# Will this change to a Trainium2 kernel pass its check?

The kernel runs 3 model parts in a row (qwen306, citri, f5) on the 8 cores of one Trainium2 chip. It is written with Tile and Bass and kept as a source tree under src/, which a build step joins into one file. The check builds it, runs it in the instruction-level simulator with the race detector on, and compares the outputs with a reference. The source before the change passes.

## The change

~~~diff
--- a/src/citri/config.py
+++ b/src/citri/config.py
@@ -7,6 +7,6 @@
 B_AT = (74, 72)
 POSITIONS = 640
 EPS = 1e-6
-WARM = {"halo": 10, "square": 4, "power": 4, "norm": 7, "gate": 9}
+WARM = {"halo": 10, "square": 4, "power": 4, "norm": 7, "gate": (5, 6)}
 EDGE = 52
 
--- a/src/citri/gate.py
+++ b/src/citri/gate.py
@@ -2,8 +2,8 @@
 from src.common.exchange import exchange
 from src.common.order import Section
 from src.common.warm import warm
+from src.f5 import setup as f5
 from src.citri.config import COLS, CT, POSITIONS, WARM
-from src.citri.halo import blank_outside
 from src.qwen306.mlp import collect
 ALU, ACT, AX = mybir.AluOpType, mybir.ActivationFunctionType, mybir.AxisListType
 def gate(k, b, fill):
@@ -27,7 +27,8 @@
         for i in range(CT):
             m = nc.tensor.matmul(ar.bank(7)[:, 8 + i : 9 + i], w.t[0:96, 576 + 128 * i : 704 + 128 * i], t["z16"][0:96, :], start=True, stop=True)
         last = s.pe(m)
-        warm(k, s, WARM["gate"], 4)
+        mod = f5.modulate(k, s, 5, None) if b == 0 else None
+        warm(k, s, WARM["gate"][b], 4)
         s.dve.need(last)
         ex = m = s.dve(nc.vector.tensor_tensor(out=t["gate"][:], in0=ar.bank(7)[:, 8:14], in1=c.span(f"b_ex{b}"), op=ALU.add))
         s.act.need(m)
@@ -38,11 +39,12 @@
         for fine in (False, True) if b == 0 else (False,):
             for i in range(CT):
                 x = t["xc0"][:, i, 2 : 2 + n] if b == 0 else t["x1"][:, i, 2 : 2 + n]
-                out = t["x1"][:, i, 0:n] if fine else t["xc1"][:, i, 0:n] if b == 0 else t["y1T"][:, i, :]
+                out = t["x1"][:, i, 0:n] if fine else t[f"xc1{i}"][:, 0:n] if b == 0 else t["y1T"][:, i, :]
                 x1 = s.dve(nc.vector.scalar_tensor_tensor(out=out, in0=t["yb"][:, i, 0:n], scalar=t["gate"][:, i : i + 1], in1=x, op0=ALU.mult, op1=ALU.add))
-            if b == 0 and not fine:
-                conv_in = blank_outside(k, s, x1)
-                s.ends_at(conv_in, t["xc1"])
+                if b == 0 and not fine:
+                    s.ends_at(x1, t[f"xc1{i}"])
+        if b == 0:
+            s.ends_at(f5.keep(k, s, 5, mod), ar.psum[2])
         k.stream.free(s, f"cse{b}", last)
         s.ends_at(ex, ar.psum[3])
         s.ends_at(x1, *(t[x] for x in ("pool", "pool16", "lsh", "z16", "gate", "yb", "x1")), c.cols[1], c.cols[2])
--- a/src/citri/halo.py
+++ b/src/citri/halo.py
@@ -5,6 +5,7 @@
         m = s.dve(k.nc.vector.memset(k.t["eA"][:, slot, :], 0.0))
     s.ends_at(m, k.t["eA"])
     s.ends_at(s.dve(k.nc.vector.memset(k.t["eS"][:], 1.0)), k.t["eS"])
+    s.ends_at(s.dve(k.nc.vector.memset(k.t["sq"][:], 0.0)), k.t["sq"])
 def edges(k):
     nc, q, t = k.nc, k.q, k.t
     k.pid = nc.vector.partition_id()
@@ -30,9 +31,9 @@
     nc, t = k.nc, k.t
     s.dve.need(ready)
     for c0, slot in ((0, 0), (90, 10)):
-        x = t["xc1"][:, :, c0 : c0 + 2]
+        y = t["yb"][:, :, c0 : c0 + 2]
         flag = t["eA"][:, bass.ds(k.pid + slot, 1), 48:49].to_broadcast([128, 6, 2])
-        m = s.dve(nc.vector.tensor_tensor(out=x, in0=x, in1=flag, op=k.alu.mult))
+        m = s.dve(nc.vector.tensor_tensor(out=y, in0=y, in1=flag, op=k.alu.mult))
     s.ends_at(m, t["eA"])
     return m
 
--- a/src/citri/mix.py
+++ b/src/citri/mix.py
@@ -5,7 +5,7 @@
 from src.common.warm import warm
 from src.f5 import setup as f5
 from src.citri.config import A_AT, B_AT, C, COLS, CT, EPS, HT, TAPS, WARM
-from src.citri.halo import own_columns
+from src.citri.halo import blank_outside, own_columns
 ALU, ACT, AX = mybir.AluOpType, mybir.ActivationFunctionType, mybir.AxisListType
 BACK = 1024.0 / C
 def diagonals(k, s, b, part):
@@ -21,7 +21,8 @@
         x.all_gather(*sums, *mod)
 def block(k, b, fill):
     nc, t, c, ar = k.nc, k.t, k.consts, k.arena
-    n, xc, dg = COLS[b], k.t[f"xc{b}"], k.t[f"dg{b}"]
+    n, dg = COLS[b], k.t[f"dg{b}"]
+    xc = [t[f"xc1{i}"] for i in range(CT)] if b else [t["xc0"][:, i, :] for i in range(CT)]
     cols = lambda name: t[name][:, :, 0:n]
     part3 = lambda bank: bank[:, 0 : 3 * n].rearrange("p (k n) -> p k n", k=3)
     tap = c.where[f"taps{b}"][1]
@@ -36,7 +37,7 @@
         for i in range(CT):
             acc = part3(ar.bank(i // 3))[:, i % 3, :]
             for j in range(TAPS):
-                m = nc.tensor.matmul(acc, dg[:, j * CT + i, :], xc[:, i, j : j + n], start=j == 0, stop=j == TAPS - 1)
+                m = nc.tensor.matmul(acc, dg[:, j * CT + i, :], xc[i][:, j : j + n], start=j == 0, stop=j == TAPS - 1)
             if i % 3 == 2:
                 s.act.need(s.pe(m))
                 u.append(s.act(nc.scalar.copy(cols("uf")[:, i - 2 : i + 1, :], part3(ar.bank(i // 3)))))
@@ -44,23 +45,18 @@
         for i in range(CT):
             for j in range(TAPS):
                 col = c.cols16[:, tap + j * CT + i : tap + j * CT + i + 1].to_broadcast([128, 128])
-                m = nc.tensor.matmul(mean, col, xc[:, i, j : j + n], start=i + j == 0, stop=i == CT - 1 and j == TAPS - 1)
+                m = nc.tensor.matmul(mean, col, xc[i][:, j : j + n], start=i + j == 0, stop=i == CT - 1 and j == TAPS - 1)
         conv = s.pe(m)
         warm(k, s, WARM["square"], 4)
         s.dve.need(conv, *u)
-        m = s.dve(nc.vector.tensor_scalar(out=t["nrm"][:, 0, 0:n], in0=mean, scalar1=1.0 / C, scalar2=None, op0=ALU.mult))
-        s.dve.need(m)
         cen, sq = [], []
         for g in range(2):
-            x = cols("uf")[:, 3 * g : 3 * g + 3, :]
-            cen.append(s.dve(nc.vector.tensor_tensor(out=cols("cen")[:, 3 * g : 3 * g + 3, :], in0=x, in1=t["nrm"][:, 0:1, 0:n].to_broadcast([128, 3, n]), op=ALU.subtract)))
+            x, wide = cols("uf")[:, 3 * g : 3 * g + 3, :], mean.unsqueeze(1).to_broadcast([128, 3, n])
+            cen.append(s.dve(nc.vector.scalar_tensor_tensor(out=cols("cen")[:, 3 * g : 3 * g + 3, :], in0=wide, scalar=-1.0 / C, in1=x, op0=ALU.mult, op1=ALU.add)))
             s.act.need(cen[g])
             sq.append(s.act(nc.scalar.activation(cols("sq")[:, 3 * g : 3 * g + 3, :], cols("cen")[:, 3 * g : 3 * g + 3, :], ACT.Square)))
-        wide, spread = spread_rstd(k, s, [t["sq"][:, i, 0:n] for i in range(CT)], [sq[i // 3] for i in range(CT)], n, BACK, EPS, 3, t["rs"], t["diag"], WARM["power"], 4)
-        if b:
-            mod = f5.modulate(k, s, 7, f5.silu_cond(k, s))
-        else:
-            warm(k, s, WARM["norm"], 4)
+        wide, spread = spread_rstd(k, s, [t["sq"][:, i, :] for i in range(CT)], [sq[i // 3] for i in range(CT)], n, BACK, EPS, 3, t["rs"], t["diag"], WARM["power"], 4)
+        warm(k, s, WARM["norm"], 4)
         s.dve.need(spread, cen[1])
         m = s.dve(nc.vector.tensor_tensor(out=cols("nrm"), in0=cols("cen"), in1=wide.unsqueeze(1).to_broadcast([128, CT, n]), op=ALU.mult))
         s.ends_at(m, ar.psum[1])
@@ -73,8 +69,6 @@
                 h.append(s.act(nc.scalar.activation(out, x, ACT.Identity, bias=bias, scale=gain)))
             else:
                 h.append(s.dve(nc.vector.tensor_scalar(out=out, in0=x, scalar1=gain, scalar2=bias, op0=ALU.mult, op1=ALU.add)))
-        if b:
-            f5.keep(k, s, 7, mod)
         gelu, sums = [], []
         for g in range(3):
             item, loaded = k.stream.use(s, f"cup{b}{g}")
@@ -115,10 +109,13 @@
                 s.act.need(last)
                 for j in range(i - 2, i + 1):
                     yb = s.act(nc.scalar.activation(t["yb"][:, j, 0:n], part3(ar.bank(j // 3))[:, j % 3, :], ACT.Identity, bias=c.col(f"b_down{b}", j)))
+        yb = blank_outside(k, s, yb) if b == 0 else yb
+        if b == 0:
+            f5.silu_cond(k, s)
         for j in range(3):
             k.stream.free(s, f"cup{b}{j}", gelu[j])
             k.stream.free(s, f"cdown{b}{j}", last)
-        s.ends_at(conv, xc, dg, c.cols16)
+        s.ends_at(conv, *(xc if b else [t["xc0"]]), dg, c.cols16)
         s.ends_at(cen[1], t["uf"])
         s.ends_at(m_up, t["cen"], t["nrm"])
         s.ends_at(spread, t["sq"])
--- a/src/citri/plan.py
+++ b/src/citri/plan.py
@@ -4,12 +4,12 @@
     "dg0": (53760, [P, 30, 128], BF16),
     "dg1": (61440, [P, 30, 128], BF16),
     "xc0": (4096, [P, 6, 96], BF16),
-    "xc1": (5248, [P, 6, 96], BF16),
+    **{f"xc1{i}": (5248 + 192 * i, [P, 96], BF16) for i in range(6)},
     "eS": (6400, [P, 2, EDGE], BF16),
     "eA": (6624, [P, 18, EDGE], BF16),
     "uf": (8576, [P, 6, 92], F32),
     "cen": (10784, [P, 6, 92], F32),
-    "sq": (12992, [P, 6, 92], BF16),
+    "sq": (35328, [P, 6, 128], BF16),
     "nrm": (14112, [P, 6, 92], F32),
     "h": (70144, [P, 6, 92], BF16),
     "hid": (71264, [P, 12, 92], BF16),
--- a/src/common/attend.py
+++ b/src/common/attend.py
@@ -1,9 +1,9 @@
 from src.common.softmax import RowStats, exp_rows, normalize
 class Attention:
-    def __init__(self, k, s, keys, tensors, stats, scores, collect, room=None, ahead=lambda u: True):
+    def __init__(self, k, s, keys, tensors, stats, scores, collect, room=None, ahead=lambda u: True, dve_brings=lambda t: False):
         self.k, self.s, self.keys = k, s, keys
         self.prob, self.probT, self.v, self.stat = (tensors[n] for n in ("prob", "probT", "V", "stat"))
-        self.emit, self.collect, self.room, self.ahead = scores, collect, room or self.pairs, ahead
+        self.emit, self.collect, self.room, self.ahead, self.dve_brings = scores, collect, room or self.pairs, ahead, dve_brings
         self.rows = RowStats(self.stat[:, stats:], 2 * len(keys))
         self.score, self.exp, self.norm, self.turned, self.back, self.mixed, self.out, self.acc = ({} for _ in range(8))
     def p(self, u):
@@ -34,7 +34,7 @@
     def bring(self, t):
         nc, s, self.back[t] = self.k.nc, self.s, []
         for b in range(0, self.keys[t], 4):
-            on_dve = b == 0 and self.keys[t] > 5
+            on_dve = b == 0 and self.dve_brings(t)
             mover = s.dve if on_dve else s.act
             mover.need(self.chunks[b // 4], self.mixed.get(t - 2))
             end = min(b + 4, self.keys[t])
--- a/src/common/exchange.py
+++ b/src/common/exchange.py
@@ -12,9 +12,9 @@
     def all_to_all(self, pairs, pattern):
         inc = sum(self.cc.remote_dma_broadcast_einops(out, src, remote_sem=self.sem, rearrange=pattern) for out, src in pairs)
         self.cc.wait_inc(self.sem, inc, acquire=[out for out, _ in pairs])
-    def all_gather(self, *moves):
+    def all_gather(self, *moves, hold=False):
         inc = sum(self.cc.remote_dma_broadcast_einops(out, src, remote_sem=self.sem, repeat=pattern) for out, src, pattern in moves)
-        self.cc.wait_inc(self.sem, inc, acquire=[out for out, _, _ in moves])
+        self.cc.wait_inc(self.sem, inc, acquire=[out for out, _, _ in moves], block_collective=hold)
     def arms(self):
         for arm in self.k.tc.SwitchCoreId([mybir.EngineType.Pool]):
             rank, me = arm.logical % 8, arm.pa.phys
--- a/src/common/norm.py
+++ b/src/common/norm.py
@@ -8,13 +8,13 @@
     return s.pe(m)
 def spread_rstd(k, s, squares, ready, n, back, eps, bank, rs, diag, idle=0, spare=None):
     nc, c = k.nc, k.consts
-    var, wide = k.arena.bank(bank)[0:n, 0:1], k.arena.bank(bank)[:, 0:n]
+    sums, wide = k.arena.bank(bank)[0 : squares[0].shape[1], 0:1], k.arena.bank(bank)[:, 0:n]
     for i, t in enumerate(squares):
         s.pe.need(ready[i])
-        m = nc.tensor.matmul(var, t, c.ones[:, 0:1], start=i == 0, stop=i == len(squares) - 1)
+        m = nc.tensor.matmul(sums, t, c.ones[:, 0:1], start=i == 0, stop=i == len(squares) - 1)
     s.dve.need(s.pe(m))
     warm(k, s, idle, spare)
-    m = s.dve(nc.vector.tensor_scalar(out=rs[0:n, :], in0=var, scalar1=back, scalar2=eps, op0=ALU.mult, op1=ALU.add))
+    m = s.dve(nc.vector.tensor_scalar(out=rs[0:n, :], in0=sums[0:n, :], scalar1=back, scalar2=eps, op0=ALU.mult, op1=ALU.add))
     s.pool.need(m)
     m = s.pool(nc.gpsimd.tensor_tensor(out=rs[0:n, :], in0=rs[0:n, :], in1=c.minus_half[0:n, :], op=ALU.pow))
     s.dve.need(m)
--- a/src/f5/attention.py
+++ b/src/f5/attention.py
@@ -23,15 +23,15 @@
     warm(k, s, WARM["gather"], 7)
     w = item.t[:].rearrange("p (k n) -> p k n", k=KT)
     s.pe.need(loaded)
-    biased = []
-    for j, (bias, scale) in enumerate(((c.span("f5_b_q"), 1.0), (f["bk8"][:], SCALE), (c.span("f5_b_v"), 1.0))):
+    biased, out = [], []
+    def project(j, bias, scale):
         for kk in range(KT):
             m = nc.tensor.matmul(ar.bank(j), w[:, kk, 128 * j : 128 * j + 128], f["hA"][:, :, kk, :], start=kk == 0, stop=kk == KT - 1)
-        last = s.pe(m)
-        s.act.need(last)
+        m = s.pe(m)
+        s.act.need(m)
         biased.append(s.act(nc.scalar.activation(f["qb"][:, j, :], ar.bank(j), ACT.Identity, bias=bias, scale=scale)))
-    out = []
-    for j in range(2):
+        return m
+    def rope(j):
         s.pe.need(biased[j])
         m = s.pe(nc.tensor.matmul(ar.bank(3 + j), f["turn"][:], f["qb"][:, j, :], start=True, stop=True))
         s.dve.need(biased[j])
@@ -40,6 +40,11 @@
         b = s.dve(nc.vector.tensor_tensor(out=f["t2"][:, j, :], in0=ar.bank(3 + j), in1=f["sinT"][:], op=ALU.mult))
         s.dve.need(a, b)
         out.append(s.dve(nc.vector.tensor_tensor(out=f["qkT"][:, j, :], in0=f["t1"][:, j, :], in1=f["t2"][:, j, :], op=ALU.add)))
+    project(0, c.span("f5_b_q"), 1.0)
+    project(1, f["bk8"][:], SCALE)
+    rope(0)
+    last = project(2, c.span("f5_b_v"), 1.0)
+    rope(1)
     s.pe.need(biased[2])
     for i in range(QT):
         m = nc.tensor.transpose(ar.bank16(5)[:, 128 * i : 128 * i + 128], f["qb"][:, 2, 128 * i : 128 * i + 128], c.ident[:])
@@ -64,7 +69,7 @@
                 dst = f["mS"][h : h + 64, 2 * t : 2 * t + 2, :].rearrange("p s t -> p (s t)")
                 m = s.act(nc.scalar.copy(dst, acc[h : h + 64, 2 * h : 2 * h + 128]))
             return m
-        a = Attention(k, s, [QT] * QT, f, 0, scores, collect)
+        a = Attention(k, s, [QT] * QT, f, 0, scores, collect, dve_brings=lambda t: t % 2 == 0)
         for _ in a.run():
             pass
         s.ends_at(a.score[7], f["qkT"])
--- a/src/f5/config.py
+++ b/src/f5/config.py
@@ -4,7 +4,7 @@
 HID, HT = 2048, 16
 EPS = 1e-6
 SCALE = 0.125
-WARM = {"square": 6, "power": 4, "norm": 8, "gather": 14, "mix": 10}
+WARM = {"square": 6, "power": 4, "norm": 8, "gather": 20, "mix": 12}
 SHIFT_A, SCALE_A, GATE_A, SHIFT_M, SCALE_M, GATE_M = range(6)
 def source(i):
     return i % 6
--- a/src/f5/mlp.py
+++ b/src/f5/mlp.py
@@ -51,25 +51,28 @@
         downs = [k.stream.use(s, f"fdown{j}") for j in range(4)]
         s.dve.need(xb)
         turned = []
+        def rows_out(half):
+            s.pe.need(turned[half])
+            rows = ar.bank16(half)[0:64, 0:512]
+            for i in range(4):
+                m = nc.tensor.transpose(rows[:, 128 * i : 128 * i + 128], f["y2T"][:, 4 * half + i, :], c.ident[:])
+            s.act.need(s.pe(m))
+            m = s.act(nc.scalar.copy(f[f"y2n{half}"][:], rows))
+            s.ends_at(m, f[f"y2n{half}"], f["y2T"], ar.psum[0])
         for i in range(KT):
             for kk in range(HT):
                 s.pe.need(downs[kk // 4][1])
                 w = downs[kk // 4][0].t[:].rearrange("p (k n) -> p k n", k=4)[:, kk % 4, 128 * i : 128 * i + 128]
                 m = nc.tensor.matmul(tile(ar.bank(6 + i // 4), i % 4), w, f["hid"][:, kk, :], start=kk == 0, stop=kk == HT - 1)
+            if i == 5:
+                rows_out(0)
             if i % 4 == 3:
                 last = s.pe(m)
                 s.dve.need(last)
                 for j in range(i - 3, i + 1):
                     y = s.dve(nc.vector.scalar_tensor_tensor(out=f["y2T"][:, j, :], in0=tile(ar.bank(6 + j // 4), j % 4), scalar=gate(GATE_M, j), in1=f["xb"][:, j, :], op0=ALU.mult, op1=ALU.add))
                 turned.append(y)
-        for half in range(2):
-            s.pe.need(turned[half])
-            rows = ar.bank16(half)[0:64, 0:512]
-            for i in range(4):
-                m = nc.tensor.transpose(rows[:, 128 * i : 128 * i + 128], f["y2T"][:, 4 * half + i, :], c.ident[:])
-            s.act.need(s.pe(m))
-            out = s.act(nc.scalar.copy(f[f"y2n{half}"][:], rows))
-            s.ends_at(out, f[f"y2n{half}"])
+        rows_out(1)
         for j in range(4):
             k.stream.free(s, f"fup{j}", up)
             k.stream.free(s, f"fdown{j}", last)
@@ -77,7 +80,7 @@
         s.ends_at(x16[-1], f["x16"])
         s.ends_at(up, f["h2"], c.rows[2])
         s.ends_at(last, f["hid"])
-        s.ends_at(out, f["y2T"], ar.psum[3], ar.psum[2], ar.psum[0], c.ident)
+        s.ends_at(y, ar.psum[3], ar.psum[2], c.ident)
 def store(k):
     nc, f, out = k.nc, k.f, k.outs[2]
     with k.tc.If(nc.sync.partition_id() == 0):
--- a/src/f5/norm.py
+++ b/src/f5/norm.py
@@ -10,9 +10,8 @@
     mean = mean_over_width(k, s, acc, [x16[:, i % tiles, :] for i in range(KT)], ready)
     warm(k, s, WARM["square"], 4)
     s.dve.need(mean)
-    m = s.dve(nc.vector.tensor_scalar(out=f["diag"][:], in0=acc, scalar1=1.0, scalar2=None, op0=ALU.mult))
-    s.dve.need(m)
-    cen = s.dve(nc.vector.tensor_tensor(out=cols("cen"), in0=x, in1=f["diag"][:].unsqueeze(1).to_broadcast([128, tiles, 64]), op=ALU.subtract))
+    wide = acc.unsqueeze(1).to_broadcast([128, tiles, 64])
+    cen = s.dve(nc.vector.scalar_tensor_tensor(out=cols("cen"), in0=wide, scalar=-1.0, in1=x, op0=ALU.mult, op1=ALU.add))
     s.act.need(cen)
     sq = s.act(nc.scalar.activation(cols("sq"), cols("cen"), ACT.Square))
     wide, m = spread_rstd(k, s, [f["sq"][:, i % tiles, :] for i in range(KT)], [sq] * KT, 64, 1.0, EPS, bank + 1, f["rs"], f["dg"], WARM["power"], 4)
@@ -28,7 +27,7 @@
             h.append(s.act(nc.scalar.activation(out[:, i, :], nrm, ACT.Identity, bias=bias, scale=gain)))
         else:
             h.append(s.dve(nc.vector.tensor_scalar(out=out[:, i, :], in0=nrm, scalar1=gain, scalar2=bias, op0=ALU.mult, op1=ALU.add)))
-    s.ends_at(m, f["cen"], f["sq"], f["diag"], ar.psum[bank // 2])
+    s.ends_at(m, f["cen"], f["sq"], ar.psum[bank // 2])
     s.dve.need(h[-1])
     return h
 
--- a/src/f5/plan.py
+++ b/src/f5/plan.py
@@ -27,7 +27,6 @@
     "t2": (61440, [P, 2, 512], BF16),
     "qkT": (63488, [P, 2, 512], BF16),
     "V": (65536, [P, 4, 128], BF16),
-    "diag": (66560, [P, 64], F32),
     "dg": (70912, [P, 64], F32),
     "prob": (20480, [P, 2, 2, 512], BF16),
     "probT": (24576, [P, 2, 1024], BF16),
--- a/src/f5/setup.py
+++ b/src/f5/setup.py
@@ -36,8 +36,7 @@
     s.dve.need(m)
     m = s.dve(nc.vector.tensor_scalar(out=f["sc16"][:], in0=f["th"][:], scalar1=0.5, scalar2=None, op0=ALU.mult))
     bk = s.dve(nc.vector.tensor_scalar(out=f["bk8"][:], in0=k.consts.span("f5_b_k"), scalar1=SCALE, scalar2=None, op0=ALU.mult))
-    s.ends_at(bk, f["th"], f["bk8"])
-    return m
+    s.ends_at(bk, f["th"], f["bk8"], f["sc16"], k.consts.cols[2])
 def modulate(k, s, bank, ready):
     f = k.f
     s.pe.need(ready)
--- a/src/qwen306/attention.py
+++ b/src/qwen306/attention.py
@@ -29,7 +29,7 @@
             if u < 2 * EARLY:
                 return ar.bank(7 * (u % 2)), (keys, a.exp.get(u - 2), x.ev_t[7])
             return ar.psum[u % 2], (keys, a.exp.get(u - 2), a.exp.get(u - 3), x.ev_r[7], x.ev_q[7])
-        a = Attention(k, s, [i + 1 for i in ORDER], q, 64, scores, collect, room, lambda u: u < 2 * EARLY or 7 in x.ev_r)
+        a = Attention(k, s, [i + 1 for i in ORDER], q, 64, scores, collect, room, lambda u: u < 2 * EARLY or 7 in x.ev_r, lambda t: ORDER[t] > 4)
         units = a.run()
         for t in range(STEPS):
             if t >= STEPS - 2:
--- a/src/schedule.py
+++ b/src/schedule.py
@@ -51,7 +51,7 @@
     f = k.f
     with exchange(k, f["hA"][:]) as x:
         f5_attention.enter(k)
-        x.all_gather((f["hA"][:].rearrange("p r k t -> p r (k t)"), f["hS"][:].rearrange("p k t -> p (k t)"), "R p f -> S p R f"))
+        x.all_gather((f["hA"][:].rearrange("p r k t -> p r (k t)"), f["hS"][:].rearrange("p k t -> p (k t)"), "R p f -> S p R f"), hold=True)
     citri_gate.turn_out(k)
     with exchange(k, f["mA"][:]) as x:
         f5_attention.attention(k)
~~~

## Review

The change touches plans, gate, mix, halo, norm, exchange and setup. Question: in what order does the schedule run the blocks and exchanges that the change touches?

~~~text
$ cat -n src/schedule.py | sed -n '1,65p'
1	from src.citri import gate as citri_gate
2	from src.citri import halo
3	from src.citri import plan as cplan
4	from src.citri.mix import mix
5	from src.common.arena import KEEP
6	from src.common.exchange import exchange
7	from src.f5 import attention as f5_attention
8	from src.f5 import mlp as f5_mlp
9	from src.f5 import plan as fplan
10	from src.qwen306 import mlp as qmlp
11	from src.qwen306 import plan as qplan
12	from src.qwen306.attention import attention
13	from src.qwen306.oproj import own_x
14	from src.qwen306.start import start, turn_vectors, vectors
15	def plans(k):
16	    plan = k.arena.plan
17	    k.q = plan(qplan.TABLE, "q") | plan(qplan.IN_RING, "q", 0)
18	    k.t = plan(cplan.TABLE, "c") | plan(cplan.IN_RING, "c", 0)
19	    k.f = plan(fplan.TABLE, "f") | plan(fplan.KEPT, "f", KEEP)
20	    k.stream.plan(qplan.loads(k.ins))
21	    k.stream.plan(cplan.loads(k.ins), cplan.ELSEWHERE)
22	    k.stream.plan(fplan.loads(k.ins))
23	def run(k):
24	    plans(k)
25	    qwen(k)
26	    citri(k)
27	    f5(k)
28	def qwen(k):
29	    q = k.q
30	    start(k)
31	    own_x(k)
32	    k.stream.fill("down2")
33	    vectors(k)
34	    halves = [tuple(q[n][:, h].rearrange("p r h t -> p r (h t)") for n in ("mixA", "mixS")) for h in range(2)]
35	    with exchange(k, q["mixA"][:]) as x:
36	        attention(k)
37	        x.all_to_all(halves, "R p S f -> S p R f")
38	    turn_vectors(k)
39	    qmlp.own_pass(k)
40	    qmlp.partner_pass(k)
41	    with exchange(k, k.t["eA"][:]) as x:
42	        qmlp.finish(k)
43	        halo.edges(k)
44	        halo.gather(k, x)
45	def citri(k):
46	    mix(k, 0, "fup1")
47	    citri_gate.gate(k, 0, "fdown1")
48	    mix(k, 1, None)
49	    citri_gate.gate(k, 1, "fdown3")
50	def f5(k):
51	    f = k.f
52	    with exchange(k, f["hA"][:]) as x:
53	        f5_attention.enter(k)
54	        x.all_gather((f["hA"][:].rearrange("p r k t -> p r (k t)"), f["hS"][:].rearrange("p k t -> p (k t)"), "R p f -> S p R f"))
55	    citri_gate.turn_out(k)
56	    with exchange(k, f["mA"][:]) as x:
57	        f5_attention.attention(k)
58	        qmlp.store(k)
59	        citri_gate.store(k)
60	        x.all_to_all([(f["mA"][:], f["mS"][:])], "R p S t -> S p R t")
61	    halves = [(f[f"y2all{i}"][:], f[f"y2n{i}"][:]) for i in range(2)]
62	    with exchange(k, *(out for out, _ in halves), stream="out", sems=2) as x:
63	        f5_mlp.mlp(k)
64	        x.to_zero(*halves)
65	    f5_mlp.store(k)
~~~

Question: where do lines 1 to 66 of src/citri/gate.py open sections, issue matmuls into PSUM and end the uses of their tiles?

~~~text
$ cat -n src/citri/gate.py | sed -n '1,66p'
1	from concourse import mybir
2	from src.common.exchange import exchange
3	from src.common.order import Section
4	from src.common.warm import warm
5	from src.citri.config import COLS, CT, POSITIONS, WARM
6	from src.citri.halo import blank_outside
7	from src.qwen306.mlp import collect
8	ALU, ACT, AX = mybir.AluOpType, mybir.ActivationFunctionType, mybir.AxisListType
9	def gate(k, b, fill):
10	    nc, q, t, c, ar = k.nc, k.q, k.t, k.consts, k.arena
11	    n = COLS[b]
12	    with Section(k, f"citri_gate{b}") as s:
13	        total = m = s.dve(nc.vector.tensor_reduce(out=t["pool"][:], in_=t["parts"][:].rearrange("p r f -> p f r"), axis=AX.X, op=ALU.add))
14	        s.sp.need(m)
15	        k.stream.pump(s, fill)
16	        s.dve.need(m)
17	        m = s.dve(nc.vector.scalar_tensor_tensor(out=t["pool16"][:], in0=t["pool"][:], scalar=1.0 / POSITIONS, in1=c.span(f"b_down{b}"), op0=ALU.mult, op1=ALU.add))
18	        half = s.dve(nc.vector.tensor_scalar(out=t["lsh"][:, b, :], in0=c.span(f"ls{b}"), scalar1=0.5, scalar2=None, op0=ALU.mult))
19	        w, _ = k.stream.use(s, f"cse{b}")
20	        s.pe.need(m)
21	        z = ar.bank(7)[0:96, 0:1]
22	        for i in range(CT):
23	            m = nc.tensor.matmul(z, w.t[:, 96 * i : 96 * i + 96], t["pool16"][:, i : i + 1], start=i == 0, stop=i == CT - 1)
24	        s.dve.need(s.pe(m))
25	        m = s.dve(nc.vector.tensor_scalar(out=t["z16"][0:96, :], in0=z, scalar1=c.col(f"b_sq{b}")[0:96, :], scalar2=0.0, op0=ALU.add, op1=ALU.max))
26	        s.pe.need(m)
27	        for i in range(CT):
28	            m = nc.tensor.matmul(ar.bank(7)[:, 8 + i : 9 + i], w.t[0:96, 576 + 128 * i : 704 + 128 * i], t["z16"][0:96, :], start=True, stop=True)
29	        last = s.pe(m)
30	        warm(k, s, WARM["gate"], 4)
31	        s.dve.need(last)
32	        ex = m = s.dve(nc.vector.tensor_tensor(out=t["gate"][:], in0=ar.bank(7)[:, 8:14], in1=c.span(f"b_ex{b}"), op=ALU.add))
33	        s.act.need(m)
34	        m = s.act(nc.scalar.activation(t["gate"][:], t["gate"][:], ACT.Tanh, scale=0.5))
35	        s.dve.need(m, half)
36	        m = s.dve(nc.vector.scalar_tensor_tensor(out=t["gate"][:], in0=t["gate"][:], scalar=1.0, in1=t["lsh"][:, b, :], op0=ALU.add, op1=ALU.mult))
37	        s.dve.need(m)
38	        for fine in (False, True) if b == 0 else (False,):
39	            for i in range(CT):
40	                x = t["xc0"][:, i, 2 : 2 + n] if b == 0 else t["x1"][:, i, 2 : 2 + n]
41	                out = t["x1"][:, i, 0:n] if fine else t["xc1"][:, i, 0:n] if b == 0 else t["y1T"][:, i, :]
42	                x1 = s.dve(nc.vector.scalar_tensor_tensor(out=out, in0=t["yb"][:, i, 0:n], scalar=t["gate"][:, i : i + 1], in1=x, op0=ALU.mult, op1=ALU.add))
43	            if b == 0 and not fine:
44	                conv_in = blank_outside(k, s, x1)
45	                s.ends_at(conv_in, t["xc1"])
46	        k.stream.free(s, f"cse{b}", last)
47	        s.ends_at(ex, ar.psum[3])
48	        s.ends_at(x1, *(t[x] for x in ("pool", "pool16", "lsh", "z16", "gate", "yb", "x1")), c.cols[1], c.cols[2])
49	        s.ends_at(x1, t["y1T"] if b else t["xc0"])
50	        s.ends_at(total, t["parts"])
51	def turn_out(k):
52	    nc, t, c, ar = k.nc, k.t, k.consts, k.arena
53	    with Section(k, "citri_out") as s:
54	        for i in range(CT):
55	            m = nc.tensor.transpose(ar.bank16(0)[0:88, 128 * i : 128 * i + 128], t["y1T"][:, i, :], c.ident[:])
56	        s.act.need(s.pe(m))
57	        m = s.act(nc.scalar.copy(t["y1all"][0:88, 0], ar.bank16(0)[0:88, 0:768]))
58	        s.ends_at(m, t["y1all"], t["y1T"], c.ident, ar.psum[0])
59	    collect(k)
60	    with exchange(k, t["y1all"][0:88], stream="out") as x:
61	        x.to_zero((t["y1all"][0:88], t["y1all"][0:88, 0]))
62	def store(k):
63	    nc, t, out = k.nc, k.t, k.outs[1]
64	    with k.tc.If(nc.sync.partition_id() == 0):
65	        for first, n, slot in ((0, 64, 0), (512, 16, 72)):
66	            nc.sync.dma_start(out=out[first : first + 8 * n, :].rearrange("(r t) d -> t r d", t=n), in_=t["y1all"][slot : slot + n])
~~~

Line 42 of src/citri/gate.py reads xc0 from column 2, and line 44 blanks after the sum. Question: which eA slots carry zeros and how does xc0 get its outer columns?

~~~text
$ cat -n src/citri/halo.py | sed -n '1,37p'
1	from concourse import bass
2	from src.common.order import Section
3	def blank_edges(k, s):
4	    for slot in (0, 17):
5	        m = s.dve(k.nc.vector.memset(k.t["eA"][:, slot, :], 0.0))
6	    s.ends_at(m, k.t["eA"])
7	    s.ends_at(s.dve(k.nc.vector.memset(k.t["eS"][:], 1.0)), k.t["eS"])
8	def edges(k):
9	    nc, q, t = k.nc, k.q, k.t
10	    k.pid = nc.vector.partition_id()
11	    with Section(k, "citri_edges") as s:
12	        for ab, (lo, hi) in enumerate(((0, 64), (64, 80))):
13	            ends = q["y0T"][:, 0:6, lo:hi].rearrange("p k (f t) -> p k f t", t=4)[:, :, :: (hi - lo) // 4 - 1, :]
14	            m = s.dve(nc.vector.tensor_copy(t["eS"][:, ab, 0:48].rearrange("p (f k t) -> p k f t", f=2, k=6), ends))
15	        s.ends_at(m, t["eS"], q["y0T"])
16	def gather(k, x):
17	    t = k.t
18	    x.all_gather((t["eA"][:, 1:17, :].rearrange("p (a r) x -> p a r x", a=2), t["eS"][:], "R p a x -> S p a R x"))
19	def own_columns(k, s):
20	    nc, q, t = k.nc, k.q, k.t
21	    xc = t["xc0"]
22	    nc.vector.tensor_copy(xc[:, :, 4:68], q["y0T"][:, 0:6, 0:64])
23	    nc.vector.tensor_copy(xc[:, :, 76:92], q["y0T"][:, 0:6, 64:80])
24	    for at, slot, last in ((0, 0, 1), (68, 2, 0), (72, 8, 1), (92, 10, 0)):
25	        src = t["eA"][:, bass.ds(k.pid + slot, 1), 24 * last : 24 * last + 24]
26	        m = s.dve(nc.vector.tensor_copy(xc[:, :, at : at + 4], src.rearrange("p o (k t) -> p (o k) t", k=6)))
27	    s.ends_at(m, xc, q["y0T"], t["eA"])
28	    return m
29	def blank_outside(k, s, ready):
30	    nc, t = k.nc, k.t
31	    s.dve.need(ready)
32	    for c0, slot in ((0, 0), (90, 10)):
33	        x = t["xc1"][:, :, c0 : c0 + 2]
34	        flag = t["eA"][:, bass.ds(k.pid + slot, 1), 48:49].to_broadcast([128, 6, 2])
35	        m = s.dve(nc.vector.tensor_tensor(out=x, in0=x, in1=flag, op=k.alu.mult))
36	    s.ends_at(m, t["eA"])
37	    return m
~~~

Question: which engine reads and writes each tile in lines 9 to 86 of src/citri/mix.py?

~~~text
$ cat -n src/citri/mix.py | sed -n '9,86p'
9	ALU, ACT, AX = mybir.AluOpType, mybir.ActivationFunctionType, mybir.AxisListType
10	BACK = 1024.0 / C
11	def diagonals(k, s, b, part):
12	    for i in range(10 * part, 10 * part + 10):
13	        m = s.dve(k.nc.vector.tensor_scalar(out=k.t[f"dg{b}"][:, i, :], in0=k.consts.ident[:], scalar1=k.consts.col(f"taps{b}", i), scalar2=None, op0=ALU.mult))
14	    s.ends_at(m, k.t[f"dg{b}"], k.consts.cols[1], k.consts.ident)
15	def mix(k, b, fill):
16	    t, f = k.t, k.f
17	    sums = [(t["parts"][:], t["part"][:], "R p f -> S p R f")]
18	    mod = [(f["mod"][:].rearrange("p (r f) -> p r f", r=8), f["modS"][:], "R p f -> S p R f")] if b else []
19	    with exchange(k, *(out for out, _, _ in sums + mod)) as x:
20	        block(k, b, fill)
21	        x.all_gather(*sums, *mod)
22	def block(k, b, fill):
23	    nc, t, c, ar = k.nc, k.t, k.consts, k.arena
24	    n, xc, dg = COLS[b], k.t[f"xc{b}"], k.t[f"dg{b}"]
25	    cols = lambda name: t[name][:, :, 0:n]
26	    part3 = lambda bank: bank[:, 0 : 3 * n].rearrange("p (k n) -> p k n", k=3)
27	    tap = c.where[f"taps{b}"][1]
28	    with Section(k, f"citri_mix{b}") as s:
29	        if b == 0:
30	            own = own_columns(k, s)
31	            warm(k, s, WARM["halo"], 4)
32	            s.pe.need(own)
33	            s.sp.need(own)
34	            k.stream.pump(s, fill)
35	        u = []
36	        for i in range(CT):
37	            acc = part3(ar.bank(i // 3))[:, i % 3, :]
38	            for j in range(TAPS):
39	                m = nc.tensor.matmul(acc, dg[:, j * CT + i, :], xc[:, i, j : j + n], start=j == 0, stop=j == TAPS - 1)
40	            if i % 3 == 2:
41	                s.act.need(s.pe(m))
42	                u.append(s.act(nc.scalar.copy(cols("uf")[:, i - 2 : i + 1, :], part3(ar.bank(i // 3)))))
43	        mean = ar.bank(2)[:, 0:n]
44	        for i in range(CT):
45	            for j in range(TAPS):
46	                col = c.cols16[:, tap + j * CT + i : tap + j * CT + i + 1].to_broadcast([128, 128])
47	                m = nc.tensor.matmul(mean, col, xc[:, i, j : j + n], start=i + j == 0, stop=i == CT - 1 and j == TAPS - 1)
48	        conv = s.pe(m)
49	        warm(k, s, WARM["square"], 4)
50	        s.dve.need(conv, *u)
51	        m = s.dve(nc.vector.tensor_scalar(out=t["nrm"][:, 0, 0:n], in0=mean, scalar1=1.0 / C, scalar2=None, op0=ALU.mult))
52	        s.dve.need(m)
53	        cen, sq = [], []
54	        for g in range(2):
55	            x = cols("uf")[:, 3 * g : 3 * g + 3, :]
56	            cen.append(s.dve(nc.vector.tensor_tensor(out=cols("cen")[:, 3 * g : 3 * g + 3, :], in0=x, in1=t["nrm"][:, 0:1, 0:n].to_broadcast([128, 3, n]), op=ALU.subtract)))
57	            s.act.need(cen[g])
58	            sq.append(s.act(nc.scalar.activation(cols("sq")[:, 3 * g : 3 * g + 3, :], cols("cen")[:, 3 * g : 3 * g + 3, :], ACT.Square)))
59	        wide, spread = spread_rstd(k, s, [t["sq"][:, i, 0:n] for i in range(CT)], [sq[i // 3] for i in range(CT)], n, BACK, EPS, 3, t["rs"], t["diag"], WARM["power"], 4)
60	        if b:
61	            mod = f5.modulate(k, s, 7, f5.silu_cond(k, s))
62	        else:
63	            warm(k, s, WARM["norm"], 4)
64	        s.dve.need(spread, cen[1])
65	        m = s.dve(nc.vector.tensor_tensor(out=cols("nrm"), in0=cols("cen"), in1=wide.unsqueeze(1).to_broadcast([128, CT, n]), op=ALU.mult))
66	        s.ends_at(m, ar.psum[1])
67	        s.dve.need(m)
68	        s.act.need(m)
69	        h = []
70	        for i in range(CT):
71	            x, out, gain, bias = t["nrm"][:, i, 0:n], t["h"][:, i, 0:n], c.col(f"g_a{b}", i), c.col(f"b_a{b}", i)
72	            if i % 2:
73	                h.append(s.act(nc.scalar.activation(out, x, ACT.Identity, bias=bias, scale=gain)))
74	            else:
75	                h.append(s.dve(nc.vector.tensor_scalar(out=out, in0=x, scalar1=gain, scalar2=bias, op0=ALU.mult, op1=ALU.add)))
76	        if b:
77	            f5.keep(k, s, 7, mod)
78	        gelu, sums = [], []
79	        for g in range(3):
80	            item, loaded = k.stream.use(s, f"cup{b}{g}")
81	            w = item.t[:, 0:3072].rearrange("p (k n) -> p k n", k=CT)
82	            s.pe.need(loaded)
83	            bank = ar.bank(4 + g)
84	            for i in range(4):
85	                acc = bank[:, n * i : n * i + n]
86	                for kk in range(CT):
~~~

Question: what do lines 86 to 129 of src/citri/mix.py wait for and end?

~~~text
$ cat -n src/citri/mix.py | sed -n '86,129p'
86	                for kk in range(CT):
87	                    s.pe.need(h[kk])
88	                    nc.tensor.matmul(acc, w[:, kk, 128 * i : 128 * i + 128], t["h"][:, kk, 0:n], start=kk == 0, stop=False)
89	                lhs, rhs = c.bias_row(f"b_up{b}", 4 * g + i, n)
90	                m = nc.tensor.matmul(acc, lhs, rhs, start=False, stop=True)
91	            m_up = s.pe(m)
92	            s.act.need(m_up)
93	            hid = t["hid"][:, 4 * g : 4 * g + 4, 0:n]
94	            gelu.append(s.act(nc.scalar.activation(hid, bank[:, 0 : 4 * n].rearrange("p (k n) -> p k n", k=4), ACT.Gelu_apprx_tanh)))
95	            s.dve.need(gelu[g])
96	            for e, (at, w0) in enumerate(((A_AT[b], 64), (B_AT[b], 16))):
97	                m = s.dve(nc.vector.tensor_reduce(out=t["sums"][:, e, 4 * g : 4 * g + 4], in_=hid[:, :, at : at + w0], axis=AX.X, op=ALU.add))
98	            sums.append(m)
99	        s.dve.need(*sums)
100	        m = s.dve(nc.vector.tensor_tensor(out=t["sums16"][:], in0=t["sums"][:, 0, :], in1=t["sums"][:, 1, :], op=ALU.add))
101	        downs = [k.stream.use(s, f"cdown{b}{j}") for j in range(3)]
102	        wd = [it.t[:, 0:3072].rearrange("p (k n) -> p k n", k=4) for it, _ in downs]
103	        s.pe.need(m, *[x for _, x in downs])
104	        for i in range(CT):
105	            for kk in range(HT):
106	                m = nc.tensor.matmul(ar.bank(7)[:, i : i + 1], wd[kk // 4][:, kk % 4, 128 * i : 128 * i + 128], t["sums16"][:, kk : kk + 1], start=kk == 0, stop=kk == HT - 1)
107	        s.dve.need(s.pe(m))
108	        part = s.dve(nc.vector.tensor_copy(t["part"][:], ar.bank(7)[:, 0:CT]))
109	        for i in range(CT):
110	            acc = part3(ar.bank(i // 3))[:, i % 3, :]
111	            for kk in range(HT):
112	                m = nc.tensor.matmul(acc, wd[kk // 4][:, kk % 4, 128 * i : 128 * i + 128], t["hid"][:, kk, 0:n], start=kk == 0, stop=kk == HT - 1)
113	            if i % 3 == 2:
114	                last = s.pe(m)
115	                s.act.need(last)
116	                for j in range(i - 2, i + 1):
117	                    yb = s.act(nc.scalar.activation(t["yb"][:, j, 0:n], part3(ar.bank(j // 3))[:, j % 3, :], ACT.Identity, bias=c.col(f"b_down{b}", j)))
118	        for j in range(3):
119	            k.stream.free(s, f"cup{b}{j}", gelu[j])
120	            k.stream.free(s, f"cdown{b}{j}", last)
121	        s.ends_at(conv, xc, dg, c.cols16)
122	        s.ends_at(cen[1], t["uf"])
123	        s.ends_at(m_up, t["cen"], t["nrm"])
124	        s.ends_at(spread, t["sq"])
125	        s.ends_at(m_up, t["h"], c.rows[2], c.ident)
126	        s.ends_at(gelu[2], ar.psum[2])
127	        s.ends_at(part, t["part"], t["sums"], t["sums16"], ar.psum[3])
128	        s.ends_at(last, t["hid"])
129	        s.ends_at(yb, t["yb"], c.cols[1], ar.psum[0])
~~~

Question: what does src/common/order.py do in need and ends_at, and what does it do at the end of a section?

~~~text
$ cat -n src/common/order.py | sed -n '1,45p'
1	from typing import NamedTuple
2	class Mark(NamedTuple):
3	    lane: object
4	    n: int
5	class Lane:
6	    def __init__(self, engine, sem):
7	        self.engine, self.sem, self.n, self.seen = engine, sem, 0, {}
8	    def __call__(self, inst):
9	        inst.then_inc(self.sem, 1)
10	        self.n += 1
11	        return Mark(self, self.n)
12	    def need(self, *marks):
13	        for m in marks:
14	            if m is not None and self.seen.get(m.lane, 0) < m.n:
15	                self.engine.wait_ge(m.lane.sem, m.n)
16	                self.seen[m.lane] = m.n
17	class Section:
18	    def __init__(self, kit, name):
19	        self.kit, self.name, nc = kit, name, kit.nc
20	        self.pe = Lane(nc.tensor, kit.sems["pe"])
21	        self.act = Lane(nc.scalar, kit.sems["act"])
22	        self.dve = Lane(nc.vector, kit.sems["dve"])
23	        self.pool = Lane(nc.gpsimd, kit.sems["pool"])
24	        self.sp = Lane(nc.sync, kit.sems["sp"])
25	        self.dmas, self.ends, self.done = {}, {}, {}
26	    def __enter__(self):
27	        self.guard = self.kit.tc.tile_critical(name=self.name, done=self.done)
28	        self.guard.__enter__()
29	        return self
30	    def dma(self, sem, out, in_, engine=None):
31	        lane = self.dmas.setdefault(id(sem), Lane(None, sem))
32	        (engine or self.kit.nc.sync).dma_start(out=out, in_=in_).then_inc(sem, 16)
33	        lane.n += 16
34	        return Mark(lane, lane.n)
35	    def ends_at(self, mark, *tensors):
36	        for t in tensors:
37	            self.ends[id(t)] = (t, mark)
38	    def __exit__(self, *exc):
39	        if exc[0] is None:
40	            for t, mark in self.ends.values():
41	                self.done.setdefault((mark.lane.sem, mark.n), []).append(t[:])
42	            for lane in (self.pe, self.act, self.dve, self.pool, self.sp, *self.dmas.values()):
43	                if lane.n:
44	                    self.done.setdefault((lane.sem, lane.n), [])
45	        return self.guard.__exit__(*exc)
~~~

Question: which byte ranges do the citri tiles in src/citri/plan.py hold, with sq moved to 35328?

~~~text
$ cat -n src/citri/plan.py | sed -n '1,48p'
1	from src.citri.config import EDGE
2	from src.common.arena import BF16, F32, P, WORK
3	TABLE = {
4	    "dg0": (53760, [P, 30, 128], BF16),
5	    "dg1": (61440, [P, 30, 128], BF16),
6	    "xc0": (4096, [P, 6, 96], BF16),
7	    "xc1": (5248, [P, 6, 96], BF16),
8	    "eS": (6400, [P, 2, EDGE], BF16),
9	    "eA": (6624, [P, 18, EDGE], BF16),
10	    "uf": (8576, [P, 6, 92], F32),
11	    "cen": (10784, [P, 6, 92], F32),
12	    "sq": (12992, [P, 6, 92], BF16),
13	    "nrm": (14112, [P, 6, 92], F32),
14	    "h": (70144, [P, 6, 92], BF16),
15	    "hid": (71264, [P, 12, 92], BF16),
16	    "yb": (16384, [P, 6, 92], F32),
17	    "x1": (18592, [P, 6, 92], F32),
18	    "sums": (20800, [P, 3, 12], F32),
19	    "sums16": (20960, [P, 12], BF16),
20	    "part": (20992, [P, 6], F32),
21	    "parts": (21024, [P, 8, 6], F32),
22	    "pool": (21216, [P, 6], F32),
23	    "pool16": (21248, [P, 6], BF16),
24	    "z16": (21280, [P, 1], BF16),
25	    "gate": (21312, [P, 6], F32),
26	    "lsh": (21344, [P, 2, 6], F32),
27	    "rs": (21408, [P, 1], F32),
28	    "diag": (21440, [P, 92], F32),
29	    "y1T": (21824, [P, 6, 88], BF16),
30	}
31	IN_RING = {"y1all": (54528, [P, 8, 768], BF16)}
32	ELSEWHERE = {"cup12": WORK + 36864, "cdown10": WORK + 43008}
33	def loads(ins):
34	    def cut(k):
35	        return lambda t: t[:, 0:3072].rearrange("p (k n) -> p k n", k=k)
36	    def rows(w):
37	        return w.rearrange("(k p) n -> p k n", p=P)
38	    out = []
39	    for b in (0, 1):
40	        for j in range(3):
41	            out.append((f"cup{b}{j}", 3072, [(cut(6), rows(ins[f"citri_w_up{b}"][:, 512 * j : 512 * (j + 1)]))]))
42	        for j in range(3):
43	            out.append((f"cdown{b}{j}", 3072, [(cut(4), rows(ins[f"citri_w_down{b}"][512 * j : 512 * (j + 1), :]))]))
44	        out.append((f"cse{b}", 1344, [
45	            (lambda t: t[:, 0:576].rearrange("p (k n) -> p k n", k=6), rows(ins[f"citri_w_sq{b}"])),
46	            (lambda t: t[0:96, 576:1344], ins[f"citri_w_ex{b}"][:, :]),
47	        ]))
48	    return out
~~~

Question: which qwen306 tiles in src/qwen306/plan.py lie near byte 35328 to 36864?

~~~text
$ cat -n src/qwen306/plan.py | sed -n '1,58p'
1	from src.common.arena import BF16, F32, P
2	from src.qwen306.config import GROUPS
3	QKV = (("q", 0, 256), ("k", 256, 128), ("v", 384, 128))
4	TABLE = {
5	    **{f"xin{i}": (2048 * i, [P, 1024], BF16) for i in range(8)},
6	    "xT": (66048, [P, 4, 8, 128], BF16),
7	    "ropeA": (20480, [P, 8, 2, 128], BF16),
8	    "ropeB": (24576, [P, 8, 2, 128], BF16),
9	    "cos": (32768, [P, 8, 64], BF16),
10	    "sin": (33792, [P, 8, 64], BF16),
11	    "gain": (35840, [P, 256], BF16),
12	    "ga16": (36352, [P, 8], BF16),
13	    "ga": (36384, [P, 8], F32),
14	    "qk": (36864, [P, 2, 384], BF16),
15	    "t1": (38400, [P, 2, 384], BF16),
16	    "t2": (39936, [P, 2, 384], BF16),
17	    "rop": (41472, [P, 2, 384], BF16),
18	    "junkx": (43008, [P, 1024], BF16),
19	    "junk": (28672, [P, 2, 384], BF16),
20	    "stat": (45056, [P, 128], F32),
21	    "qkT": (45568, [P, 3, 1024], BF16),
22	    "V": (51712, [P, 8, 128], BF16),
23	    "prob": (0, [P, 2, 2, 1024], BF16),
24	    "probT": (8192, [P, 2, 2048], BF16),
25	    "mixS": (53760, [P, 2, 8, 2, 64], BF16),
26	    "mixA": (57856, [P, 2, 8, 2, 64], BF16),
27	    "xo": (61952, [P, 1024], BF16),
28	    "xoT": (64000, [P, 8, 128], BF16),
29	    "x2T": (0, [P, 8, 128], F32),
30	    "sqT": (16384, [P, 8, 128], BF16),
31	    "h2T": (18432, [P, 8, 128], BF16),
32	    "hidO": (20480, [P, 12, 128], BF16),
33	    "hidP": (23552, [P, 12, 128], BF16),
34	    "h2P": (8576, [P, 8, 128], BF16),
35	    "h2S": (14720, [P, 8, 128], BF16),
36	    "partS": (10624, [P, 8, 128], F32),
37	    "partR": (70144, [P, 8, 128], F32),
38	    "sil": (26624, [P, 2, 512], F32),
39	    "rb": (30720, [P, 128], F32),
40	    "y0T": (31232, [P, 8, 128], BF16),
41	    "y0n": (33280, [P, 1024], BF16),
42	}
43	IN_RING = {"y0all": (33024, [P, 8, 1024], BF16)}
44	def loads(ins):
45	    def cut(k):
46	        return lambda t: t[:].rearrange("p (k n) -> p k n", k=k)
47	    def rows(w):
48	        return w.rearrange("(k p) n -> p k n", p=P)
49	    block = lambda at, n: lambda t: t[:, 8 * at : 8 * (at + n)].rearrange("p (k n) -> p k n", k=8)
50	    out = [("wqkv", 4096, [(block(at, n), ins[f"qwen306_w_{w}"].rearrange("(p k) n -> p k n", k=8)) for w, at, n in QKV])]
51	    for j in range(4):
52	        out.append((f"wo{j}", 4096, [(cut(4), rows(ins["qwen306_w_o"][512 * j : 512 * (j + 1), :]))]))
53	    for j in range(GROUPS):
54	        for w in ("gate", "up"):
55	            out.append((f"{w}{j}", 4096, [(cut(8), rows(ins[f"qwen306_w_{w}"][:, 512 * j : 512 * (j + 1)]))]))
56	    for j in range(GROUPS):
57	        out.append((f"down{j}", 4096, [(cut(4), rows(ins["qwen306_w_down"][512 * j : 512 * (j + 1), :]))]))
58	    return out
~~~

Question: which f5 tiles in src/f5/plan.py lie near byte 35328 to 36864?

~~~text
$ cat -n src/f5/plan.py | sed -n '1,55p'
1	from src.common.arena import BF16, F32, P
2	KEPT = {
3	    "turn": (5504, [P, P], BF16),
4	    "cosT": (6144, [P, 512], BF16),
5	    "sinT": (7168, [P, 512], BF16),
6	}
7	TABLE = {
8	    "cnat": (74240, [P, 2, 4, 32], BF16),
9	    "c32": (66048, [32, 2, 512], BF16),
10	    "spread": (68096, [32, P], BF16),
11	    "th": (58880, [P, 8], F32),
12	    "sc16": (58912, [P, 8], BF16),
13	    "modS": (58944, [P, 6], F32),
14	    "mod": (58976, [P, 48], F32),
15	    "mod1": (59168, [P, 16], F32),
16	    "mb": (59232, [P, 16], F32),
17	    "bk8": (59296, [P, 1], F32),
18	    "rs": (59328, [P, 1], F32),
19	    "xb": (0, [P, 8, 64], F32),
20	    "cen": (2048, [P, 8, 64], F32),
21	    "nrm": (4096, [P, 8, 64], F32),
22	    "sq": (6144, [P, 8, 64], BF16),
23	    "hS": (7168, [P, 8, 64], BF16),
24	    "hA": (8192, [P, 8, 8, 64], BF16),
25	    "qb": (16384, [P, 3, 512], BF16),
26	    "t1": (59392, [P, 2, 512], BF16),
27	    "t2": (61440, [P, 2, 512], BF16),
28	    "qkT": (63488, [P, 2, 512], BF16),
29	    "V": (65536, [P, 4, 128], BF16),
30	    "diag": (66560, [P, 64], F32),
31	    "dg": (70912, [P, 64], F32),
32	    "prob": (20480, [P, 2, 2, 512], BF16),
33	    "probT": (24576, [P, 2, 1024], BF16),
34	    "stat": (28672, [P, 32], F32),
35	    "mS": (28800, [P, 8, 64], BF16),
36	    "mA": (29824, [P, 8, 64], BF16),
37	    "x2": (30848, [P, 8, 64], F32),
38	    "h2": (66816, [P, 8, 64], BF16),
39	    "hid": (67840, [P, 16, 64], BF16),
40	    "y2T": (69888, [P, 8, 64], BF16),
41	    "x16": (71168, [P, 8, 64], BF16),
42	    **{f"y2n{i}": (53376 + 1024 * i, [64, 512], BF16) for i in range(2)},
43	    **{f"y2all{i}": (36864 + 8192 * i, [64, 8, 512], BF16) for i in range(2)},
44	}
45	def loads(ins):
46	    def cut(k, a=0, b=None):
47	        return lambda t: t[:].rearrange("p (k n) -> p k n", k=k)[:, :, a:b]
48	    def rows(w):
49	        return w.rearrange("(k p) n -> p k n", p=P)
50	    out = [(f"fmod{j}", 3072, [(cut(8), rows(ins["f5_w_mod"][:, 384 * j : 384 * (j + 1)]))]) for j in range(2)]
51	    out.append(("fqkv", 3072, [(cut(8, 128 * j, 128 * (j + 1)), rows(ins[f"f5_w_{n}"])) for j, n in enumerate("qkv")]))
52	    out += [(f"fwo{j}", 4096, [(cut(4), rows(ins["f5_w_o"][512 * j : 512 * (j + 1), :]))]) for j in range(2)]
53	    out += [(f"fup{j}", 4096, [(cut(8), rows(ins["f5_w_up"][:, 512 * j : 512 * (j + 1)]))]) for j in range(4)]
54	    out += [(f"fdown{j}", 4096, [(cut(4), rows(ins["f5_w_down"][512 * j : 512 * (j + 1), :]))]) for j in range(4)]
55	    return out
~~~

Question: in src/f5/setup.py, what do silu_cond, modulate and keep read, write and end?

~~~text
$ cat -n src/f5/setup.py | sed -n '1,66p'
1	from concourse import mybir
2	from src.f5.config import GATE_A, GATE_M, KT, SCALE, SCALE_A, SCALE_M
3	ALU, ACT = mybir.AluOpType, mybir.ActivationFunctionType
4	def load(k, s):
5	    for j, n in enumerate(("f5_cos", "f5_sin")):
6	        m = s.dma(k.loads[14], k.f["cnat"][:, j], k.ins[n].rearrange("(i p) f -> p i f", p=128))
7	    s.ends_at(m, k.f["cnat"])
8	def tables(k, s):
9	    nc, f, c, ar = k.nc, k.f, k.consts, k.arena
10	    a = s.pool(nc.gpsimd.memset(f["turn"][:], 0.0))
11	    b = s.pool(nc.gpsimd.memset(f["spread"][:], 0.0))
12	    s.pool.need(a, b)
13	    for odd, fill in ((1, 1.0), (0, -1.0)):
14	        half = f["turn"][:].rearrange("p (i e) -> p i e", e=2)[:, :, odd]
15	        turn = s.pool(nc.gpsimd.affine_select(out=half, in_=half, pattern=[[-2, 64]], compare_op=ALU.not_equal, fill=fill, base=odd - 1, channel_multiplier=1))
16	    wide = f["spread"][:].rearrange("p (h i e) -> p h i e", h=2, e=2)
17	    spread = s.pool(nc.gpsimd.affine_select(out=wide, in_=wide, pattern=[[0, 2], [-1, 32], [0, 2]], compare_op=ALU.not_equal, fill=1.0, base=0, channel_multiplier=1))
18	    for j in range(2):
19	        for i in range(4):
20	            m = nc.tensor.transpose(ar.bank16(7)[0:32, 512 * j + 128 * i : 512 * j + 128 * i + 128], f["cnat"][:, j, i, :], c.ident[:])
21	    s.dve.need(s.pe(m))
22	    m = s.dve(nc.vector.tensor_copy(f["c32"][:].rearrange("p j n -> p (j n)"), ar.bank16(7)[0:32, :]))
23	    s.pe.need(m, spread)
24	    for j, n in enumerate(("cosT", "sinT")):
25	        m = s.pe(nc.tensor.matmul(ar.bank(7), f["spread"][:], f["c32"][:, j, :], start=True, stop=True))
26	        s.dve.need(m)
27	        m = s.dve(nc.vector.tensor_copy(f[n][:], ar.bank(7)))
28	        s.pe.need(m)
29	    s.ends_at(turn, f["turn"])
30	    s.ends_at(m, f["spread"], f["cnat"], f["c32"], f["cosT"], f["sinT"], ar.psum[3], c.ident)
31	def silu_cond(k, s):
32	    nc, f, cond = k.nc, k.f, k.consts.span("f5_cond")
33	    m = s.act(nc.scalar.activation(f["th"][:], cond, ACT.Tanh, scale=0.5))
34	    s.dve.need(m)
35	    m = s.dve(nc.vector.scalar_tensor_tensor(out=f["th"][:], in0=f["th"][:], scalar=1.0, in1=cond, op0=ALU.add, op1=ALU.mult))
36	    s.dve.need(m)
37	    m = s.dve(nc.vector.tensor_scalar(out=f["sc16"][:], in0=f["th"][:], scalar1=0.5, scalar2=None, op0=ALU.mult))
38	    bk = s.dve(nc.vector.tensor_scalar(out=f["bk8"][:], in0=k.consts.span("f5_b_k"), scalar1=SCALE, scalar2=None, op0=ALU.mult))
39	    s.ends_at(bk, f["th"], f["bk8"])
40	    return m
41	def modulate(k, s, bank, ready):
42	    f = k.f
43	    s.pe.need(ready)
44	    for i in range(6):
45	        item, loaded = k.stream.use(s, f"fmod{i // 3}")
46	        s.pe.need(loaded)
47	        w = item.t[:].rearrange("p (k n) -> p k n", k=KT)
48	        for kk in range(KT):
49	            m = k.nc.tensor.matmul(k.arena.bank(bank)[:, i : i + 1], w[:, kk, 128 * (i % 3) : 128 * (i % 3) + 128], f["sc16"][:, kk : kk + 1], start=kk == 0, stop=kk == KT - 1)
50	    last = s.pe(m)
51	    for j in range(2):
52	        k.stream.free(s, f"fmod{j}", last)
53	    s.ends_at(last, f["sc16"])
54	    return last
55	def keep(k, s, bank, done):
56	    s.dve.need(done)
57	    m = s.dve(k.nc.vector.tensor_tensor(out=k.f["modS"][:], in0=k.arena.bank(bank)[:, 0:6], in1=k.consts.span("f5_b_mod"), op=ALU.add))
58	    s.ends_at(m, k.f["modS"], k.consts.cols[2])
59	    return m
60	def derived(k, s):
61	    nc, f, c = k.nc, k.f, k.consts
62	    for j, (scale, gate, bias) in enumerate(((SCALE_A, GATE_A, "f5_b_o"), (SCALE_M, GATE_M, "f5_b_down"))):
63	        nc.vector.tensor_scalar(out=f["mod1"][:, 8 * j : 8 * j + 8], in0=f["mod"][:, 8 * scale : 8 * scale + 8], scalar1=1.0, scalar2=None, op0=ALU.add)
64	        m = s.dve(nc.vector.tensor_tensor(out=f["mb"][:, 8 * j : 8 * j + 8], in0=f["mod"][:, 8 * gate : 8 * gate + 8], in1=c.span(bias), op=ALU.mult))
65	    s.ends_at(m, f["mod"], f["mod1"], f["mb"], c.cols[2])
66	    return m
~~~

sq moves to 35328 and ends at 36864, where cup12 starts, and shares 35840 onward with q gain and ga; dg0 at 53760 to 61440 covers th, sc16 and bk8, now written in mix0. The hazards are sq zeroed too early and psum[2] ending early. Question: where are blank_edges, the q tiles gain and ga, spread_rstd and silu_cond set or called?

~~~text
$ grep -rnE 'blank_edges|\["gain"\]|\["ga"\]|\["ga16"\]|spread_rstd|silu_cond|WARM =|ORDER|EARLY|diagonals|f5.*(load|tables|derived)\(|def plan|ELSEWHERE|WARM\["gate|pump\(|\.fill\(' src
src/citri/mix.py:3:from src.common.norm import spread_rstd
src/citri/mix.py:11:def diagonals(k, s, b, part):
src/citri/mix.py:34:            k.stream.pump(s, fill)
src/citri/mix.py:59:        wide, spread = spread_rstd(k, s, [t["sq"][:, i, 0:n] for i in range(CT)], [sq[i // 3] for i in range(CT)], n, BACK, EPS, 3, t["rs"], t["diag"], WARM["power"], 4)
src/citri/mix.py:61:            mod = f5.modulate(k, s, 7, f5.silu_cond(k, s))
src/citri/config.py:10:WARM = {"halo": 10, "square": 4, "power": 4, "norm": 7, "gate": 9}
src/citri/gate.py:15:        k.stream.pump(s, fill)
src/citri/gate.py:30:        warm(k, s, WARM["gate"], 4)
src/citri/plan.py:32:ELSEWHERE = {"cup12": WORK + 36864, "cdown10": WORK + 43008}
src/citri/halo.py:3:def blank_edges(k, s):
src/schedule.py:15:def plans(k):
src/schedule.py:21:    k.stream.plan(cplan.loads(k.ins), cplan.ELSEWHERE)
src/schedule.py:32:    k.stream.fill("down2")
src/qwen306/start.py:12:        ga = s.dma(k.loads[9], q["ga16"][:], ins["qwen306_g_a"].rearrange("(p k) -> p k", k=8), nc.scalar)
src/qwen306/start.py:14:        k.stream.pump(s, "wqkv", (nc.sync, nc.scalar, nc.scalar))
src/qwen306/start.py:27:        g = s.act(nc.scalar.copy(q["gain"][:], gain))
src/qwen306/start.py:28:        s.ends_at(g, q["gain"])
src/qwen306/start.py:32:        m = s.dve(nc.vector.tensor_copy(q["ga"][:], q["ga16"][:]))
src/qwen306/start.py:33:        s.ends_at(m, q["ga"], q["ga16"])
src/qwen306/start.py:35:    k.stream.fill("wo3")
src/qwen306/start.py:40:        f5_tables(k, s)
src/qwen306/start.py:47:        f5_load(k, s)
src/qwen306/mlp.py:4:from src.citri.halo import blank_edges
src/qwen306/mlp.py:5:from src.citri.mix import diagonals
src/qwen306/mlp.py:34:        diagonals(k, s, int(second), j)
src/qwen306/mlp.py:55:            k.stream.pump(s, "cdown10")
src/qwen306/mlp.py:64:            blank_edges(k, s)
src/qwen306/mlp.py:71:            k.stream.pump(s, "fqkv")
src/qwen306/attention.py:5:ORDER = (0, 1, 2, 3, 4, 5, 7, 6)
src/qwen306/attention.py:6:EARLY = 4
src/qwen306/attention.py:18:            i, h = ORDER[u // 2], u % 2
src/qwen306/attention.py:25:            dst, ns = place_of(q, ORDER[t])
src/qwen306/attention.py:28:            keys = x.ev_r[ORDER[u // 2]]
src/qwen306/attention.py:29:            if u < 2 * EARLY:
src/qwen306/attention.py:32:        a = Attention(k, s, [i + 1 for i in ORDER], q, 64, scores, collect, room, lambda u: u < 2 * EARLY or 7 in x.ev_r)
src/qwen306/attention.py:36:                for _ in range(EARLY):
src/qwen306/qkv.py:49:                w, g = self.item.t[:, 8 * at + n * kk : 8 * at + n * kk + n], q["ga"][:, kk : kk + 1]
src/qwen306/qkv.py:54:        s.ends_at(self.scaled, q["ga"])
src/qwen306/qkv.py:58:            wide = lambda e: q["gain"][:, 128 * kind + e : 128 * kind + e + 64].unsqueeze(1).to_broadcast([128, 8, 64])
src/qwen306/qkv.py:63:        s.ends_at(self.tables, q["gain"], q["cos"], q["sin"])
(49 lines in all)
~~~

Question: in src/qwen306/mlp.py, in which section are sq, eA and eS set by blank_edges?

~~~text
$ cat -n src/qwen306/mlp.py | sed -n '44,118p'
44	            w = item[kk // 4][0].t[:].rearrange("p (k n) -> p k n", k=4)[:, kk % 4, 128 * m8 : 128 * m8 + 128]
45	            m = nc.tensor.matmul(bank, w, hid[:, kk, :], start=kk == 0, stop=kk == HT - 1)
46	        if m8 % 4 == 3:
47	            last = s.pe(m)
48	            each(m8 // 4, last)
49	    return last
50	def own_pass(k):
51	    nc, q, ar = k.nc, k.q, k.arena
52	    with exchange(k, q["h2P"][:]) as x:
53	        with Section(k, "qwen_own") as s:
54	            h = oproj(k, s)
55	            k.stream.pump(s, "cdown10")
56	            s.ends_at(h[-1], ar.psum[2])
57	            for b in (0, 4):
58	                s.act.need(h[b + 3])
59	                m = s.act(nc.scalar.copy(flat(q["h2S"][:, b : b + 4, :]), flat(q["h2T"][:, b : b + 4, :])))
60	            s.ends_at(m, q["h2S"])
61	            last, prod = gate_up(k, s, q["h2T"], q["hidO"], h, False)
62	            s.ends_at(last, q["h2T"])
63	            s.ends_at(prod[-1], q["hidO"])
64	            blank_edges(k, s)
65	        x.to_partner(q["h2P"][:], q["h2S"][:])
66	def partner_pass(k):
67	    nc, q, ar = k.nc, k.q, k.arena
68	    with exchange(k, q["partR"][:]) as x:
69	        with Section(k, "qwen_partner") as s:
70	            last, prod = gate_up(k, s, q["h2P"], q["hidP"], [None] * KT, True)
71	            k.stream.pump(s, "fqkv")
72	            s.ends_at(last, q["h2P"])
73	            out = []
74	            def keep(b, mark):
75	                s.act.need(mark)
76	                out.append(s.act(nc.scalar.copy(flat(q["partS"][:, 4 * b : 4 * b + 4, :]), ar.bank(4 + b))))
77	            last = down(k, s, q["hidP"], prod, 2, keep)
78	            s.ends_at(last, q["hidP"], *(k.stream.items[f"down{j}"].t for j in range(GROUPS)))
79	            s.ends_at(out[-1], q["partS"], ar.psum[2])
80	        x.to_partner(q["partR"][:], q["partS"][:])
81	def finish(k):
82	    nc, q, c, ar = k.nc, k.q, k.consts, k.arena
83	    with Section(k, "qwen_down") as s:
84	        half = []
85	        def add_x(b, mark):
86	            s.dve.need(mark)
87	            part = flat(q["x2T"][:, 4 * b : 4 * b + 4, :])
88	            half.append(s.dve(nc.vector.tensor_tensor(out=part, in0=ar.bank(6 + b), in1=part, op=ALU.add)))
89	        last = down(k, s, q["hidO"], [None] * GROUPS, 3, add_x)
90	        for j in range(GROUPS):
91	            k.stream.free(s, f"down{j}", last)
92	        s.ends_at(last, q["hidO"])
93	        s.ends_at(half[-1], q["x2T"], ar.psum[3])
94	    with Section(k, "qwen_out") as s:
95	        y = [s.dve(nc.vector.tensor_tensor(out=flat(q["y0T"][:, b : b + 2, :]), in0=flat(q["x2T"][:, b : b + 2, :]), in1=flat(q["partR"][:, b : b + 2, :]), op=ALU.add)) for b in range(0, KT, 2)]
96	        for kk in range(KT):
97	            s.pe.need(y[kk // 2])
98	            m = nc.tensor.transpose(ar.bank16(0)[:, 128 * kk : 128 * kk + 128], q["y0T"][:, kk, :], c.ident[:])
99	        turned = s.pe(m)
100	        s.act.need(turned)
101	        out = s.act(nc.scalar.copy(q["y0n"][:], ar.bank16(0)))
102	        nc.scalar.preload_act_table(ACT.Gelu_apprx_tanh)
103	        s.ends_at(y[-1], q["x2T"], q["partR"])
104	        s.ends_at(turned, q["y0T"], c.ident)
105	        s.ends_at(out, q["y0n"], ar.psum[0])
106	def collect(k):
107	    y = k.q["y0all"]
108	    with Section(k, "qwen_collect") as s:
109	        m = s.pool(k.nc.gpsimd.tensor_copy(y[:, 0], k.q["y0n"][:]))
110	        s.ends_at(m, y, k.q["y0n"])
111	    with exchange(k, y[:], stream="out") as x:
112	        x.to_zero((y[:], y[:, 0]))
113	def store(k):
114	    nc, y, out = k.nc, k.q["y0all"], k.outs[0]
115	    with k.tc.If(nc.sync.partition_id() == 0):
116	        nc.sync.dma_start(out=out[384:896, :].rearrange("(r t) d -> t r d", t=64), in_=y[0:64])
117	        for j, tile in enumerate((7, 0, 1, 2)):
118	            nc.sync.dma_start(out=out[128 * tile : 128 * tile + 128, :].rearrange("(r t) d -> t r d", t=16), in_=y[64 + 16 * j : 80 + 16 * j])
~~~

gain, ga16 and ga leave 35328 to 36864 free once qkv has ended, and blank_edges runs in qwen_own. sc16, th and bk8 are listed in mix0. Not opened: the body of warm, and the library rules for scalar_tensor_tensor. Question: does the changed kernel pass the check?

## Verdict

1. sq moves to 35328 and ends at 35328 + 6*128*2 = 36864, where cup12 starts. y0n ends at 33280 + 2048 = 35328; gain and ga end in qkv, ga16 already in src/qwen306/start.py. The memset in qwen_own gives the columns past n a value, and the scaling in spread_rstd reads rows 0 to n of the sums.
2. th, sc16 and bk8 lie in dg0 (53760 to 61440). In mix0 ACT writes th after yb, which waited for PE past conv. Done lists the three, and in gate0 PE waits for the later DVE mark of pool16 before reading sc16.
3. Bank 5 is written in gate0 and read by keep behind mod; warm writes bank 4, and PE accesses psum[2] first in mix1. A later writer of cols[2] is unlikely.
4. Blanking yb gives xc1 = xc0 there; slots 0 and 17 are zero and own_columns copies them, so zeros remain. The eA read waits for ACT.
5. The mean is read from bank 2 while PE writes banks 3 and 4. The risk that weighs most, sc16 and dg0 sharing bytes, comes out ordered. Open: operand rules of scalar_tensor_tensor with a broadcast, likely accepted.

Forecast: passes.

## The check

~~~text
tile_stack_qwen306_citri_f5.py: 30 modules, 1553 lines
Relative error of output 0 in the simulator: 2.984e-03
Relative error of output 1 in the simulator: 3.466e-03
Relative error of output 2 in the simulator: 4.301e-03
1 passed
~~~

## What the pass rests on

The check passed with relative errors of at most 4.301e-03, so the changed kernel is accepted. The widened sq is read over 128 columns while the squares write n of them, and the memset in blank_edges is what gives the rest a value. Question: does the check fail on the read of those columns when that one line is gone?

The change widens sq to 128 columns, and spread_rstd now feeds all 128 to PE, while the Square activations in src/citri/mix.py write columns 0 to n, at most 92. The memset of sq in blank_edges in src/citri/halo.py writes columns 92 to 127 ahead of mix0. Without it the sums matmul of mix0 reads SBUF bytes that were never written through sq, so the check of reads should stop the run, although the rows past n of the sum are not used.

~~~diff
--- a/src/citri/halo.py
+++ b/src/citri/halo.py
@@ -5,7 +5,6 @@
         m = s.dve(k.nc.vector.memset(k.t["eA"][:, slot, :], 0.0))
     s.ends_at(m, k.t["eA"])
     s.ends_at(s.dve(k.nc.vector.memset(k.t["eS"][:], 1.0)), k.t["eS"])
-    s.ends_at(s.dve(k.nc.vector.memset(k.t["sq"][:], 0.0)), k.t["sq"])
 def edges(k):
     nc, q, t = k.nc, k.q, k.t
     k.pid = nc.vector.partition_id()
~~~

Likely a bad read: the build should succeed and the simulator should stop at a matmul of spread_rstd in citri_mix0, reporting bytes of c_sq as partially uninitialized.

~~~text
tile_stack_qwen306_citri_f5.py: 30 modules, 1552 lines
E   concourse.bass_interp.WorkerFailure: Worker process crashed during simulation: 1 (exit code 1), 2 (exit code 1), 3 (exit code 1), 4 (exit code 1), 5 (exit code 1), 6 (exit code 1), 7 (exit code 1), 8 (exit code 1)
E   Worker 1 raised RuntimeError: Attempt to read data for sbuf tensor timed_kernel/c_sq_169 (id: 80) accessed memory that's partially uninitialized [len(self.mem_ids) = 179]
E   caused by RuntimeError: in instruction I-3558: OpDebugInfo(OpDebugInfoData { op_name: None, tensorizer_id: None, filename: Some("tile_stack_qwen306_citri_f5.py"), lineno: Some(281), bass_funcname: Some("common_norm__spread_rstd"), kernel_name: Some("test_tile_stack_qwen306_citri_f5:timed_kernel"), 
E   (The other workers' errors are in this exception's `raised`, and on stderr.)
1 failed
~~~

## Why

The change makes src/citri/mix.py hand spread_rstd all 128 columns of each of the six slices of the citri tile sq, while the Square activations write n of them, from column 0 on. The added memset in blank_edges, src/citri/halo.py, gives the remaining columns a value through sq. With the memset the check passed; with that one line removed, worker 1 stopped in spread_rstd on a partially uninitialized read of c_sq. The runs do not isolate the other parts, such as modulate in gate0, the bytes that sc16 shares with dg0, or block_collective.

In the source before the change and in the version that passed, the sq columns read by the sums matmuls had been written through sq; the version whose matmuls read past the written columns failed.

Read before the verdict: src/schedule.py:1-65, src/citri/gate.py:1-66, src/citri/halo.py:1-37, src/citri/mix.py:9-86, src/citri/mix.py:86-129, src/common/order.py:1-45, src/citri/plan.py:1-48, src/qwen306/plan.py:1-58, src/f5/plan.py:1-55, src/f5/setup.py:1-66, src/qwen306/mlp.py:44-118.
